# Will this change to a Trainium2 kernel pass its check?

The kernel runs 3 model parts in a row (gemma270, modernb, openelm) on the 8 cores of one Trainium2 chip. It is written with Tile and Bass and kept as a source tree under src/, which a build step joins into one file. The check builds it, runs it in the instruction-level simulator with the race detector on, and compares the outputs with a reference. The source before the change passes.

## The change

~~~diff
--- a/src/common/core.py
+++ b/src/common/core.py
@@ -18,6 +18,8 @@
             self.nc.vector.memset(self.tile("eps")[:, at : at + 1], value)
         at = self.columns[value]
         return self.tile("eps")[:, at : at + 1]
+    def gain_block(self, first, tiles, n):
+        return self.tile("gains")[:, first : first + tiles].unsqueeze(2).to_broadcast([128, tiles, n])
     def gain(self, row):
         return self.tile("gains")[:, row : row + 1]
 
--- a/src/common/norms.py
+++ b/src/common/norms.py
@@ -4,12 +4,16 @@
     for k in range(tiles):
         done = core.nc.tensor.matmul(out, ones[:], src[:, k, :], start=k == 0, stop=k == tiles - 1)
     return done
-def rstd(core, sums, n, eps, tag="rstd", bufs=2, out=None):
+def rstd(core, sums, n, eps, tag="rstd", bufs=2, out=None, plus=None):
     parts, size = sums.shape
     log = core.tmp("rstd_ln", [P, size], F32, bufs)
     if out is None:
         out = core.tmp(tag, [P, size], F32, bufs)
-    core.act(log[0:parts], sums, ACT.Ln, bias=core.eps(n * eps)[0:parts])
+    if plus is None:
+        core.act(log[0:parts], sums, ACT.Ln, bias=core.eps(n * eps)[0:parts])
+    else:
+        core.nc.vector.tensor_tensor(log[0:parts], sums, plus[:], ALU.add)
+        core.act(log[0:parts], log[0:parts], ACT.Ln)
     core.act(out[0:parts], log[0:parts], ACT.Exp, scale=-0.5)
     return out
 def squares(core, src, shape, tag="sq"):
--- a/src/common/stream.py
+++ b/src/common/stream.py
@@ -1,6 +1,6 @@
 from src.common.order import as_written
 RING = 6
-ROW = 256
+ROW = 512
 class Stream:
     def __init__(self, core):
         self.core = core
--- a/src/gemma270/ffn.py
+++ b/src/gemma270/ffn.py
@@ -1,12 +1,14 @@
-from src.common.hw import ACT, ALU, BF16, P
+from src.common.hw import ACT, ALU, BF16, F32, P
 from src.common.matmul import cols, project
-from src.gemma270.config import DIM_TILES, HIDDEN_BANKS, HIDDEN_TILES
-from src.gemma270.project import output_bank
+from src.gemma270.config import DIM_TILES, G_M2, HIDDEN_BANKS, HIDDEN_TILES
+from src.gemma270.project import add_normed, output_bank
 class Ffn:
     def __init__(self, core, i, g):
         self.core, self.i, self.g = core, i, g
         self.acc, self.sums = output_bank(core, g)
         self.last = None
+    def add(self):
+        add_normed(self.core, self.g, self.acc, self.sums, G_M2 + 5 * self.i, self.core.tile(f"g{self.i}.eps2{self.g.tag}"))
     def down(self, f):
         core, s, n = self.core, f"g{self.i}.", self.g.size
         hid, w = core.tile(s + "hid" + self.g.tag), core.stream[f"{s}w_down{f // 4}"]
@@ -15,15 +17,17 @@
             self.last = core.nc.tensor.matmul(self.acc[:, o, :], w[:, f % 4, cols(o)], hid[:, f, :], start=start, stop=stop, skip_group_check=True)
     def run(self, first, last):
         core, s, n, step = self.core, f"g{self.i}.", self.g.size, self.g.hidden_step
-        h, hid = core.tile(s + "h2" + self.g.tag), core.tile(s + "hid" + self.g.tag)
+        h, hid, r = (core.tile(s + t + self.g.tag) for t in ("h2", "hid", "r2"))
         for t in range(first, last, step):
             ps = core.arena.bank(HIDDEN_BANKS[t // step % 2], [step * 2 * n])[:, 0 : step * 2 * n].rearrange("p (f j n) -> p f j n", f=step, j=2)
             for f in range(step):
                 c, at = (t + f) // 4, cols((t + f) % 4)
                 project(core, ps[:, f, 0, :], core.stream[f"{s}w_gate{c}"], at, h, DIM_TILES)
                 project(core, ps[:, f, 1, :], core.stream[f"{s}w_up{c}"], at, h, DIM_TILES)
-            a = core.tmp("act", [P, step, n], BF16, 2)
-            core.act(a[:], ps[:, :, 0, :], ACT.Gelu_apprx_tanh)
+            a = core.tmp("act", [P, step, n], BF16)
+            gate = core.tmp("gate", [P, step, n], F32)
+            core.nc.vector.tensor_tensor(gate[:], ps[:, :, 0, :], r[:].unsqueeze(1).to_broadcast([P, step, n]), ALU.mult)
+            core.act(a[:], gate[:], ACT.Gelu_apprx_tanh)
             core.nc.vector.tensor_tensor(hid[:, t : t + step, :], a[:], ps[:, :, 1, :], ALU.mult)
             for f in range(t - step, t):
                 if f >= 0:
--- a/src/gemma270/plan.py
+++ b/src/gemma270/plan.py
@@ -3,7 +3,7 @@
 from src.common.stream import rows_of
 from src.gemma270.config import A, DIM_TILES, GROUPS, HIDDEN_TILES, LAYERS, TOKENS
 STAGES = ["g0.preA", "g0.preB", "g0.attA", "g0.outA", "g0.ffnA", "g0.attB", "g0.postA", "g1.preA", "g0.outB", "g0.ffnB"]
-STAGES += ["g1.attA", "g1.outA", "g1.preB", "g1.ffnA", "g1.attB", "g1.postA", "g1.outB", "g1.ffnB", "g1.postB"]
+STAGES += ["g1.attA", "g1.preB", "g1.outA", "g1.ffnA", "g1.attB", "g1.postA", "g1.outB", "g1.ffnB", "g1.postB"]
 def buffers():
     n = TOKENS
     b = [
@@ -35,6 +35,8 @@
                 Buf(s + "vals" + t, [g.key_tiles, 256], BF16, s + "pre" + t, s + "attB"),
                 Buf(s + "mix" + t, [2, 4, m], BF16, s + "att" + t, s + "out" + t),
                 Buf(s + "h2" + t, [DIM_TILES, m], BF16, s + "out" + t, s + end),
+                Buf(s + "r2" + t, [m], F32, s + "out" + t, s + end),
+                Buf(s + "eps2" + t, [m], F32, s + "out" + t, f"g{i}.postA" if g is A else "g1.postB" if i else "g1.preB"),
                 Buf(s + "hid" + t, [HIDDEN_TILES, m], BF16, s + "ffn" + t, s + end),
             ]
     return b
--- a/src/gemma270/project.py
+++ b/src/gemma270/project.py
@@ -8,14 +8,16 @@
     bank = core.arena.bank(g.out_bank, [DIM_TILES * n])
     own = g.sum_bank == g.out_bank
     return view(bank, DIM_TILES, n), bank[:, DIM_TILES * n : (DIM_TILES + 1) * n] if own else None
-def add_normed(core, g, ps, sums, first_gain):
+def add_normed(core, g, ps, sums, first_gain, plus=None):
     n, x, v = g.size, core.tile("g.x" + g.tag), core.nc.vector
-    sums = core.arena.bank(g.sum_bank, [n]) if sums is None else sums
-    r = norms.rms(core, sums, ps, DIM_TILES, n, DIM, EPS)
-    z = core.tmp("work_a", [P, DIM_TILES, n], F32)
-    v.tensor_tensor(z[:], ps, r[:].unsqueeze(1).to_broadcast([P, DIM_TILES, n]), ALU.mult)
-    for k in range(DIM_TILES):
-        v.scalar_tensor_tensor(x[:, k, :], z[:, k, :], core.gain(first_gain + k), x[:, k, :], ALU.mult, ALU.add)
+    shape = [P, DIM_TILES, n]
+    sums = core.arena.bank(g.sum_bank, [n])[:, 0:n] if sums is None else sums
+    norms.column_sums(core, sums, norms.squares(core, ps, [DIM_TILES, n]), DIM_TILES)
+    z = core.tmp("work_a", shape, F32)
+    v.tensor_tensor(z[:], ps, core.gain_block(first_gain, DIM_TILES, n), ALU.mult)
+    r = norms.rstd(core, sums, DIM, EPS, plus=plus)
+    v.tensor_tensor(z[:], z[:], r[:].unsqueeze(1).to_broadcast(shape), ALU.mult)
+    v.tensor_tensor(x[:], x[:], z[:], ALU.add)
 def project_out(core, i, g):
     s, n = f"g{i}.", g.size
     m, w = core.tile(s + "mix" + g.tag), core.stream[s + "w_o"]
@@ -23,7 +25,10 @@
     for o in range(DIM_TILES):
         chain(core, ps[:, o, :], [(w[:, 2 * a + e, cols(o)], m[:, e, a, :]) for a in range(4) for e in range(2)])
     add_normed(core, g, ps, sums, G_A2 + 5 * i)
-    x = core.tile("g.x" + g.tag)
-    r = norms.rms(core, core.arena.bank(g.sum_bank, [n]), x[:], DIM_TILES, n, DIM, EPS)
-    norms.scale_columns(core, core.tile(s + "h2" + g.tag), x, lambda t: core.gain(G_M + 5 * i + t), r, DIM_TILES)
+    x, h, r, plus = (core.tile(t + g.tag) for t in ("g.x", s + "h2", s + "r2", s + "eps2"))
+    core.nc.vector.tensor_tensor(h[:], x[:], core.gain_block(G_M + 5 * i, DIM_TILES, n), ALU.mult)
+    sums = core.arena.bank(g.sum_bank, [n])[:, 0:n]
+    norms.column_sums(core, sums, norms.squares(core, x[:], [DIM_TILES, n]), DIM_TILES)
+    norms.rstd(core, sums, DIM, EPS, out=r)
+    core.nc.vector.tensor_scalar(plus[:], sums, DIM * EPS, (DIM * EPS) ** 2, ALU.mult, ALU.add)
 
--- a/src/openelm/attend.py
+++ b/src/openelm/attend.py
@@ -1,7 +1,7 @@
 from src.common import softmax
 from src.common.arena import view
 from src.common.hw import ACT, ALU, BF16, F32, P
-from src.openelm.cache import couple, parts
+from src.openelm.cache import parts
 from src.openelm.config import COUPLES, KEY_PARTS, PAST, ROWS, SEQS, SLOTS
 def rows_of(tile, n, j=None):
     t = tile[:, j, :] if j is not None else tile[:]
@@ -31,13 +31,13 @@
     nc.scalar.copy(pt_new[:], new[0:SEQS, 0:ROWS])
     mix(core, pt, pt_new)
 def mix(core, pt, pt_new):
-    nc, past, v = core.nc, core.stream["o.v_past"], core.tile("o.v")
+    nc, vals, v = core.nc, core.tile("o.vals"), core.tile("o.v")
     ps = view(core.arena.bank(3, [COUPLES * 8]), COUPLES, 8)
     for n in range(COUPLES):
         k = parts(n)
         out = ps[0:k, n, 0 : 4 if n == 4 else 8]
         for j in range(SLOTS):
-            nc.tensor.matmul(out, couple(past, n, j), rows_of(pt, n, j), start=j == 0, stop=False)
+            nc.tensor.matmul(out, vals[:, n, j, 0:k], rows_of(pt, n, j), start=j == 0, stop=False)
         new = v[:, 0:128] if n < 3 else v[:, 128 : 128 + k]
         nc.tensor.matmul(out, new, rows_of(pt_new, n), start=False, stop=True)
     x, y = core.tile("o.mix_x"), core.tile("o.mix_y")
--- a/src/openelm/cache.py
+++ b/src/openelm/cache.py
@@ -1,15 +1,20 @@
 from src.common.arena import view
 from src.common.hw import BF16
 from src.openelm.config import COUPLES, KEY_PARTS, PAST, SLOTS
-def couple(tile, n, j):
-    return tile[:, n, j, 0 : parts(n)]
+PAIRS = [((c, 0), (c, 1)) for c in range(3)] + [((0, 2), (1, 2)), ((2, 2),)]
 def parts(n):
-    return 64 if n == 4 else 128
-def key_columns(core):
+    return 64 * len(PAIRS[n])
+def key_columns(core, n):
     nc, past, keys = core.nc, core.stream["o.k_past"], core.tile("o.keys")
-    for n in range(COUPLES):
-        ps = view(core.arena.bank(7, [1024], BF16), SLOTS, KEY_PARTS)
+    ps = view(core.arena.bank(7, [1024], BF16), SLOTS, KEY_PARTS)
+    for half, (c, k) in enumerate(PAIRS[n]):
         for j in range(SLOTS):
-            nc.tensor.transpose(ps[0 : parts(n), j, :], couple(past, n, j), core.tile("ident")[0:KEY_PARTS, 0:KEY_PARTS])
-        nc.vector.tensor_copy(keys[0 : parts(n), n, 0:PAST], ps[0 : parts(n)].rearrange("p j f -> p (j f)"))
+            out = ps[64 * half : 64 * half + 64, j, :]
+            nc.tensor.transpose(out, past[:, c, k, 64 * j : 64 * j + 64], core.tile("ident")[0:KEY_PARTS, 0:KEY_PARTS])
+    nc.vector.tensor_copy(keys[0 : parts(n), n, 0:PAST], ps[0 : parts(n)].rearrange("p j f -> p (j f)"))
+def value_rows(core):
+    past, vals = core.stream["o.v_past"], core.tile("o.vals")
+    for n, pairs in enumerate(PAIRS):
+        for half, (c, k) in enumerate(pairs):
+            core.nc.gpsimd.tensor_copy(vals[:, n, :, 64 * half : 64 * half + 64], past[:, c, k, :].rearrange("p (j e) -> p j e", j=SLOTS))
 
--- a/src/openelm/plan.py
+++ b/src/openelm/plan.py
@@ -6,6 +6,7 @@
 def buffers():
     return [
         Buf("o.keys", [COUPLES, PAST + 1], BF16, "o.cache", "o.att"),
+        Buf("o.vals", [COUPLES, 8, 128], BF16, "m.ffn", "o.att", parts=120),
         Buf("o.x", [6, SEQS], F32, "o.qkv", "o.out"),
         Buf("o.h", [DIM_TILES, SEQS], BF16, "o.qkv", "o.qkv"),
         Buf("o.qk", [8, SEQS], BF16, "o.qkv", "o.att"),
@@ -27,15 +28,8 @@
         Buf("o.y_rows", [1536], BF16, "end", "end", parts=ALL_SEQS),
     ]
 def cache(core):
-    loads = []
-    for n in ("k_past", "v_past"):
-        own = tokens.own(core, core.ins[f"openelm_{n}"].rearrange("(c r) k (p j) e -> r p c k j e", r=8, j=8))
-        low, high = slice(0, 64), slice(64, 128)
-        rows = slice(0, 120)
-        pieces = [((rows, c, slice(0, 8), half), own[:, c, k]) for c in range(3) for k, half in ((0, low), (1, high))]
-        pieces += [((rows, n, slice(0, 8), half), own[:, c, 2]) for c, n, half in ((0, 3, low), (1, 3, high), (2, 4, low))]
-        loads.append((f"o.{n}", pieces, [5, 8, 128], 120))
-    return loads
+    own = lambda n: tokens.own(core, core.ins[f"openelm_{n}"].rearrange("(c r) k (p j) e -> r p c k (j e)", r=8, j=8))
+    return [(f"o.{n}", [((slice(0, 120), c), own(n)[:, c]) for c in range(3)], [3, 3, 512], 120) for n in ("k_past", "v_past")]
 def weights(ins):
     w = lambda name: ins[f"openelm_{name}"][:, :]
     heads = w("w_o").rearrange("(k g e) n -> k e g n", k=3, g=4)
--- a/src/schedule.py
+++ b/src/schedule.py
@@ -8,7 +8,7 @@
 from src.gemma270.ffn import Ffn
 from src.modernb import attend as m_attend, config as m_config, ffn as m_ffn, load as m_load, output as m_output, plan as m_plan, project as m_project, qkv as m_qkv
 from src.openelm import attend as o_attend, cache as o_cache, config as o_config, ffn as o_ffn, output as o_output, plan as o_plan, project as o_project, qkv as o_qkv
-STAGES = ["load"] + g_plan.STAGES[:2] + ["late"] + g_plan.STAGES[2:]
+STAGES = ["load"] + g_plan.STAGES[:5] + ["late"] + g_plan.STAGES[5:]
 STAGES += ["o.cache", "m.qkv", "m.att", "m.out", "m.ffn", "o.qkv", "o.att", "o.out", "o.ffn", "end"]
 def buffers():
     shared = [
@@ -47,10 +47,11 @@
 def late_loads(core):
     rows = g_config.late_gains(core.ins) + m_config.gain_rows(core.ins) + o_config.gain_rows(core.ins)
     return [(core.tile("gain_rows2"), consts.gain_pieces(18, rows)), m_load.loads(core), consts.table_load(core)]
-def late(core):
+def late_gains(core):
     consts.gain_columns(core, core.tile("gain_rows2"), 18, 88)
     root = 640.0**0.5
     scale_gains(core, [(g_config.G_A2, 30, root, root), (m_config.G_A, 24, 768.0**0.5, 0.0), (o_config.G_M, 12, 1536.0**0.5, 0.0), (o_config.G_KN, 1, 8.0, 0.0)])
+def late_tables(core):
     consts.unpack_tables(core)
     m_load.to_columns(core)
     m_load.mask(core)
@@ -70,23 +71,27 @@
     with behind(core, turned, sent):
         g_load.mask(core)
     with behind(core, *last, sent):
-        late(core)
+        late_gains(core)
     ffn_b = None
     for i in range(2):
+        if i:
+            ffn_b.add()
         with behind(core, *([ffn_b.last] if i else [])):
             g_attend.attend(core, i, A)
+        if i:
+            g_qkv.keys_values(core, i, B)
         g_project.project_out(core, i, A)
         if i:
-            g_project.add_normed(core, B, ffn_b.acc, ffn_b.sums, g_config.G_M2 + 5 * (i - 1))
-            g_qkv.keys_values(core, i, B)
             g_qkv.queries(core, i, B)
         split = 0 if i else 8
         ffn_a = Ffn(core, i, A).run(0, split or 16)
-        with behind(core, *([ffn_a.last] if ffn_a.last else [])):
+        with behind(core, ffn_a.last):
+            if i == 0:
+                late_tables(core)
             g_attend.attend(core, i, B)
         if split:
             ffn_a.run(split, 16)
-        g_project.add_normed(core, A, ffn_a.acc, ffn_a.sums, g_config.G_M2 + 5 * i)
+        ffn_a.add()
         if i == 0:
             g_qkv.tables(core, 1)
             g_qkv.keys_values(core, 1, A)
@@ -95,7 +100,7 @@
             g_output.finish(core, A)
         g_project.project_out(core, i, B)
         ffn_b = Ffn(core, i, B).run(0, 16)
-    g_project.add_normed(core, B, ffn_b.acc, ffn_b.sums, g_config.G_M2 + 5)
+    ffn_b.add()
     g_output.finish(core, B)
     g_output.send(core, A, (4, 5))
     g_output.store(core, A)
@@ -106,15 +111,18 @@
     core.stream = Stream(core)
     begin(core)
     gemma(core)
-    o_cache.key_columns(core)
+    for n in range(5):
+        o_cache.key_columns(core, n)
+    weights = o_plan.weights(core.ins)
+    core.stream.run([*o_plan.cache(core)[1:], *weights[:1]])
     m_qkv.qkv(core)
-    weights = o_plan.weights(core.ins)
     core.stream.hold(core.tile("m.keys"), core.tile("m.vals"))
-    core.stream.run([*o_plan.cache(core)[1:], *weights])
+    core.stream.run(weights[1:])
     m_attend.attend(core)
     g_output.send(core, B, (0, 1))
     m_project.project_out(core)
     m_ffn.ffn(core)
+    o_cache.value_rows(core)
     o_qkv.take(core)
     o_qkv.qkv(core)
     m_output.send(core)
~~~

## Review

The diff moves the "late" stage behind g0.ffnA in STAGES of src/schedule.py and splits late into late_gains and late_tables, so tile lifetimes shift. Which buffers does src/schedule.py declare with stage names, and which of them name the stage late?

~~~text
$ cat -n src/schedule.py | sed -n '1,72p'
1	from src.common import consts, core as core_module
2	from src.common.arena import Arena, Buf
3	from src.common.hw import BF16, F32
4	from src.common.order import as_written, behind
5	from src.common.stream import Stream
6	from src.gemma270 import attend as g_attend, config as g_config, load as g_load, output as g_output, plan as g_plan, project as g_project, qkv as g_qkv
7	from src.gemma270.config import A, B
8	from src.gemma270.ffn import Ffn
9	from src.modernb import attend as m_attend, config as m_config, ffn as m_ffn, load as m_load, output as m_output, plan as m_plan, project as m_project, qkv as m_qkv
10	from src.openelm import attend as o_attend, cache as o_cache, config as o_config, ffn as o_ffn, output as o_output, plan as o_plan, project as o_project, qkv as o_qkv
11	STAGES = ["load"] + g_plan.STAGES[:2] + ["late"] + g_plan.STAGES[2:]
12	STAGES += ["o.cache", "m.qkv", "m.att", "m.out", "m.ffn", "o.qkv", "o.att", "o.out", "o.ffn", "end"]
13	def buffers():
14	    shared = [
15	        Buf("tables", [132], F32, "load", "late"),
16	        Buf("gain_rows", [128], BF16, "load", "load", parts=18),
17	        Buf("gain_rows2", [128], BF16, "load", "late", parts=70),
18	        Buf("gains", [88], F32, "load", "end"),
19	        Buf("ident", [128], BF16, "load", "end"),
20	        Buf("ones", [128], BF16, "load", "end"),
21	        Buf("head_ones", [128], BF16, "load", "end"),
22	        Buf("turn", [128], BF16, "late", "end"),
23	        Buf("owner", [4], BF16, "late", "end"),
24	        Buf("where", [2], F32, "load", "late"),
25	        Buf("eps", [8], F32, "load", "end"),
26	    ]
27	    return shared + g_plan.buffers() + m_plan.buffers() + o_plan.buffers()
28	def scale_gains(core, parts):
29	    g = core.tile("gains")
30	    for first, count, scale, shift in parts:
31	        consts.affine(core, g[:, first : first + count], g[:, first : first + count], scale, shift)
32	def begin(core):
33	    core.act.want("Exp")
34	    consts.make(core)
35	    x, turn = g_load.loads(core)
36	    gains = core.tile("gain_rows")
37	    for place, src in consts.gain_pieces(0, g_config.early_gains(core.ins)):
38	        core.nc.scalar.dma_start(out=gains[place], in_=src)
39	    consts.where(core)
40	    weights = g_plan.weights(core.ins, 0)
41	    core.stream.run([x, weights[0], turn, *weights[1:4], *late_loads(core)])
42	    g_load.x_to_columns(core)
43	    consts.gain_columns(core, gains, 0, 18)
44	    root = 640.0**0.5
45	    scale_gains(core, [(g_config.G_A, 10, root, root), (g_config.G_KN, 4, 16.0, 0.0)])
46	    g_load.turns_to_columns(core)
47	def late_loads(core):
48	    rows = g_config.late_gains(core.ins) + m_config.gain_rows(core.ins) + o_config.gain_rows(core.ins)
49	    return [(core.tile("gain_rows2"), consts.gain_pieces(18, rows)), m_load.loads(core), consts.table_load(core)]
50	def late(core):
51	    consts.gain_columns(core, core.tile("gain_rows2"), 18, 88)
52	    root = 640.0**0.5
53	    scale_gains(core, [(g_config.G_A2, 30, root, root), (m_config.G_A, 24, 768.0**0.5, 0.0), (o_config.G_M, 12, 1536.0**0.5, 0.0), (o_config.G_KN, 1, 8.0, 0.0)])
54	    consts.unpack_tables(core)
55	    m_load.to_columns(core)
56	    m_load.mask(core)
57	def gemma(core):
58	    keys, _ = o_plan.cache(core)
59	    first, rest = g_plan.weights(core.ins, 0)[4:6], g_plan.weights(core.ins, 0)[6:]
60	    g_qkv.tables(core, 0, "k", on_act=True)
61	    g_qkv.keys_values(core, 0, A)
62	    core.stream.run(first)
63	    core.stream.hold(core.tile("g0.keysA"), core.tile("g0.valsA"))
64	    core.stream.run([*rest, *g_plan.weights(core.ins, 1), keys, *m_plan.weights(core.ins)])
65	    sent, matmul = g_qkv.keys_values(core, 0, B)
66	    g_qkv.tables(core, 0, "q", on_act=True)
67	    with behind(core, matmul), as_written(core, "PE"):
68	        _, turned = g_qkv.queries(core, 0, A)
69	        last = g_qkv.queries(core, 0, B)
70	    with behind(core, turned, sent):
71	        g_load.mask(core)
72	    with behind(core, *last, sent):
~~~

Lines 11-27 show that tables, gain_rows2 and where live through late, and turn and owner begin at late; placement is not in those lines. The diff adds a m.ffn to o.att tile and src/schedule.py imports the arena. How does src/common/arena.py place tiles from these stage names?

~~~text
$ cat -n src/common/arena.py | sed -n '1,70p'
1	from src.common.hw import BANK_BYTES, BANK_F32, BF16, F32, P, width
2	SBUF_BYTES = 207 * 1024
3	SCRATCH_BYTES = 29 * 1024
4	class Buf:
5	    def __init__(self, name, shape, dtype, first, last, parts=P):
6	        self.name, self.shape, self.dtype, self.first, self.last, self.parts = name, list(shape), dtype, first, last, parts
7	        size = width(dtype)
8	        for n in shape:
9	            size *= n
10	        self.bytes = -(-size // 32) * 32
11	        self.offset = None
12	def lay_out(bufs, stages):
13	    order = {s: i for i, s in enumerate(stages)}
14	    top, done = 0, []
15	    for b in sorted(bufs, key=lambda b: -b.bytes):
16	        lo, hi = order[b.first], order[b.last]
17	        assert lo <= hi, b.name
18	        near = sorted((d for d in done if order[d.first] <= hi and order[d.last] >= lo), key=lambda d: d.offset)
19	        at = 0
20	        for d in near:
21	            if at + b.bytes <= d.offset:
22	                break
23	            at = max(at, d.offset + d.bytes)
24	        b.offset = at
25	        done.append(b)
26	        top = max(top, at + b.bytes)
27	    return top
28	class Arena:
29	    def __init__(self, tc, stack, bufs, stages):
30	        self.bufs = {b.name: b for b in bufs}
31	        assert len(self.bufs) == len(bufs)
32	        self.fixed = lay_out(bufs, stages)
33	        self.ring_bytes = (SBUF_BYTES - SCRATCH_BYTES - self.fixed) // 64 * 64
34	        print("bytes: fixed", self.fixed, "ring", self.ring_bytes)
35	        assert self.ring_bytes > 0
36	        self.sbuf = stack.enter_context(tc.sbuf_pool(name="arena", bufs=1))
37	        self.psum = stack.enter_context(tc.psum_pool(name="banks", bufs=1))
38	        self.at = 0
39	        self.count = 0
40	        self.tiles = {}
41	    def tile(self, name):
42	        if name not in self.tiles:
43	            b = self.bufs[name]
44	            self.tiles[name] = self.sbuf.tile([b.parts, *b.shape], b.dtype, name=f"a_{b.name}", tag=f"a_{b.name}", offset=b.offset)
45	        return self.tiles[name]
46	    def chunk(self, name, shape, dtype=BF16, parts=P):
47	        size = width(dtype)
48	        for n in shape:
49	            size *= n
50	        size = -(-size // 64) * 64
51	        if self.at + size > self.ring_bytes:
52	            self.at = 0
53	        at, self.at = self.at, self.at + size
54	        return self.sbuf.tile([parts, *shape], dtype, name=f"w_{name}", tag=f"w_{name}", offset=self.fixed + at)
55	    def bank(self, first, shape, dtype=F32, parts=P):
56	        size = width(dtype)
57	        for n in shape:
58	            size *= n
59	        banks = -(-size // BANK_BYTES)
60	        assert first + banks <= 8
61	        self.count += 1
62	        whole = self.psum.tile([P, banks * BANK_F32 * 4 // width(dtype)], dtype, name=f"b{first}_{self.count}", tag=f"b{first}_{self.count}", offset=first * BANK_BYTES)
63	        return whole
64	def view(tile, *dims, parts=P, start=0):
65	    n = 1
66	    for d in dims:
67	        n *= d
68	    flat = tile[0:parts, start : start + n]
69	    if len(dims) == 1:
70	        return flat
~~~

Lines 12-27 and 41-45 show that tiles can share bytes when their stage intervals do not meet, and that a tile is made when first named, so use outside its interval is the hazard. In src/schedule.py m_load.loads is called in late_loads and m_load.to_columns in late. Which tiles of modernb begin or end at late, and which stage names bound them?

~~~text
$ cat -n src/modernb/plan.py | sed -n '1,45p'
1	from src.common.arena import Buf
2	from src.common.hw import BF16, F32, I32
3	from src.common.stream import rows_of
4	from src.modernb.config import DIM_TILES, HIDDEN_TILES, TOKENS
5	def buffers():
6	    n = TOKENS
7	    return [
8	        Buf("m.turn_rows", [2, 4, 32], BF16, "late", "late", parts=n),
9	        Buf("m.turn_raw", [2, 32], BF16, "load", "late", parts=n),
10	        Buf("m.cos", [n], F32, "late", "m.qkv"),
11	        Buf("m.sin", [n], F32, "late", "m.qkv"),
12	        Buf("m.key_pos", [512], I32, "late", "late"),
13	        Buf("m.gap", [512], F32, "late", "late"),
14	        Buf("m.mask", [512], BF16, "late", "m.att"),
15	        Buf("m.x", [DIM_TILES, n], F32, "m.qkv", "m.ffn"),
16	        Buf("m.xb", [DIM_TILES, n], BF16, "m.qkv", "m.ffn"),
17	        Buf("m.h", [DIM_TILES, n], BF16, "m.qkv", "m.qkv"),
18	        Buf("m.k", [DIM_TILES, n], BF16, "m.qkv", "m.att"),
19	        Buf("m.v", [768], BF16, "m.qkv", "m.att", parts=n),
20	        Buf("m.q", [DIM_TILES, 2, n], BF16, "m.qkv", "m.att"),
21	        Buf("m.keys", [8, DIM_TILES, n], BF16, "m.qkv", "m.att"),
22	        Buf("m.vals", [4, 768], BF16, "m.qkv", "m.att"),
23	        Buf("m.mix", [DIM_TILES, n], BF16, "m.att", "m.out"),
24	        Buf("m.h2", [DIM_TILES, n], BF16, "m.out", "m.ffn"),
25	        Buf("m.hid", [HIDDEN_TILES, n], BF16, "m.ffn", "m.ffn"),
26	        Buf("m.y", [DIM_TILES, n], BF16, "m.ffn", "end"),
27	        Buf("m.y_rows", [768], BF16, "m.ffn", "end", parts=n),
28	    ]
29	def weights(ins):
30	    w = lambda name: ins[f"modernb_{name}"][:, :]
31	    return [
32	        ("m.w_k", rows_of(w("w_k"), 6), [6, 768]),
33	        ("m.w_v", rows_of(w("w_v"), 6), [6, 768]),
34	        ("m.w_q", rows_of(w("w_q"), 6), [6, 768]),
35	        ("m.w_o", rows_of(w("w_o"), 6), [6, 768]),
36	        ("m.w_gate", rows_of(w("w_gate"), 6), [6, 1152]),
37	        ("m.w_up", rows_of(w("w_up"), 6), [6, 1152]),
38	        ("m.w_down", rows_of(w("w_down"), 9), [9, 768]),
39	    ]
~~~

The arena lines answered how bytes are shared; the diff also adds r2 and eps2 to src/gemma270/plan.py and swaps g1.preB with g1.outA. Which intervals do the gemma tiles have there?

~~~text
$ cat -n src/gemma270/plan.py | sed -n '1,75p'
1	from src.common.arena import Buf
2	from src.common.hw import BF16, F32, I32
3	from src.common.stream import rows_of
4	from src.gemma270.config import A, DIM_TILES, GROUPS, HIDDEN_TILES, LAYERS, TOKENS
5	STAGES = ["g0.preA", "g0.preB", "g0.attA", "g0.outA", "g0.ffnA", "g0.attB", "g0.postA", "g1.preA", "g0.outB", "g0.ffnB"]
6	STAGES += ["g1.attA", "g1.outA", "g1.preB", "g1.ffnA", "g1.attB", "g1.postA", "g1.outB", "g1.ffnB", "g1.postB"]
7	def buffers():
8	    n = TOKENS
9	    b = [
10	        Buf("g.x_rows", [2, 640], BF16, "load", "load", parts=80),
11	        Buf("g.turn_rows", [2, 2, 128], BF16, "load", "load", parts=80),
12	        Buf("g.cos", [n], F32, "load", "g1.preA"),
13	        Buf("g.sin", [n], F32, "load", "g1.preA"),
14	        Buf("g.key_pos", [256], I32, "g0.preB", "g0.preB"),
15	        Buf("g.mask", [256], BF16, "g0.preB", "g1.attB"),
16	        Buf("g.y", [DIM_TILES, n], BF16, "g1.postA", "m.out"),
17	    ]
18	    for g in GROUPS:
19	        b.append(Buf("g.x" + g.tag, [DIM_TILES, g.size], F32, "load", "g1.post" + g.tag))
20	        b.append(Buf("g.y_rows" + g.tag, [2, 640], BF16, "g1.postA", "m.out", parts=g.size // 2))
21	    for i in range(LAYERS):
22	        for kind in ("qc", "qs", "kc", "ks"):
23	            b.append(Buf(f"g{i}.{kind}", [2, n], F32, f"g{i}.preA" if i == 0 else "g0.ffnA", f"g{i}.preB"))
24	        for g in GROUPS:
25	            s, t, m = f"g{i}.", g.tag, g.size
26	            end = "attB" if g is A else "ffnB"
27	            b += [
28	                Buf(s + "h" + t, [DIM_TILES, m], BF16, s + "pre" + t, s + "pre" + t),
29	                Buf(s + "k" + t, [2, m], BF16, s + "pre" + t, s + "att" + t),
30	                Buf(s + "v" + t, [256], BF16, s + "pre" + t, s + "att" + t, parts=m),
31	                Buf(s + "q" + t, [2, g.blocks, 4, 32], BF16, s + "pre" + t, s + "att" + t),
32	                Buf(s + "qsq" + t, [2, g.blocks, 4, 32], BF16, s + "pre" + t, s + "att" + t),
33	                Buf(s + "rq" + t, [g.blocks], F32, s + "att" + t, s + "att" + t),
34	                Buf(s + "keys" + t, [8, 2, m], BF16, s + "pre" + t, s + "attB"),
35	                Buf(s + "vals" + t, [g.key_tiles, 256], BF16, s + "pre" + t, s + "attB"),
36	                Buf(s + "mix" + t, [2, 4, m], BF16, s + "att" + t, s + "out" + t),
37	                Buf(s + "h2" + t, [DIM_TILES, m], BF16, s + "out" + t, s + end),
38	                Buf(s + "hid" + t, [HIDDEN_TILES, m], BF16, s + "ffn" + t, s + end),
39	            ]
40	    return b
41	def weights(ins, i):
42	    w = lambda name: ins[f"gemma270_{name}"][i]
43	    s = f"g{i}."
44	    loads = [
45	        (s + "w_k", rows_of(w("w_k"), 5), [5, 256]),
46	        (s + "w_v", rows_of(w("w_v"), 5), [5, 256]),
47	        (s + "w_q", rows_of(w("w_q"), 5), [5, 1024]),
48	        (s + "w_o", rows_of(w("w_o"), 8), [8, 640]),
49	    ]
50	    for c in range(4):
51	        cols = slice(512 * c, 512 * c + 512)
52	        loads.append((f"{s}w_gate{c}", rows_of(w("w_gate")[:, cols], 5), [5, 512]))
53	        loads.append((f"{s}w_up{c}", rows_of(w("w_up")[:, cols], 5), [5, 512]))
54	        loads.append((f"{s}w_down{c}", rows_of(w("w_down")[cols, :], 4), [4, 640]))
55	    return loads
~~~

Plan lines 28 and 23 bound g1.hB and the g1 tables by g1.preB, while the diff runs queries of B after project_out of A; modernb lines 8-14 bound late tiles. The late tables now run inside the open accumulation of ffn_a. Which PSUM banks does each module take, per every bank call in src?

~~~text
$ grep -rnE 'bank\(|_bank|BANKS|GROUPS|Group\(|TOKENS =|DIM_TILES =|HIDDEN_TILES =|tmp\(' src
src/modernb/norm.py:8:    sums = core.arena.bank(banks[0], [TOKENS])
src/modernb/norm.py:10:    mean = core.tmp("rstd_ln", [P, TOKENS], F32)
src/modernb/norm.py:12:    c = core.tmp("work_a", shape, F32)
src/modernb/norm.py:14:    r = norms.rms(core, core.arena.bank(banks[1], [TOKENS]), c[:], DIM_TILES, TOKENS, DIM, EPS)
src/modernb/config.py:1:TOKENS = 64
src/modernb/config.py:3:DIM_TILES = 6
src/modernb/config.py:5:HIDDEN_TILES = 9
src/modernb/output.py:7:    ps = view(core.arena.bank(7, [768], BF16), DIM_TILES, 128)
src/modernb/project.py:8:    ps = view(core.arena.bank(0, [384]), DIM_TILES, TOKENS)
src/modernb/ffn.py:9:        ps = view(core.arena.bank(3 + f % 4, [2 * TOKENS]), 2, TOKENS)
src/modernb/ffn.py:12:        g = core.tmp("act", [P, TOKENS], BF16)
src/modernb/ffn.py:15:    ps = view(core.arena.bank(0, [384]), DIM_TILES, TOKENS)
src/modernb/attend.py:8:    ps = core.arena.bank(a % 4, [512])
src/modernb/attend.py:15:    ps = view(core.arena.bank(4 + a % 2, [512], BF16), KEY_TILES, P)
src/modernb/attend.py:18:    pt = core.tmp("turned", [P, KEY_TILES, P], BF16)
src/modernb/attend.py:21:    ps = core.arena.bank(6 + a % 2, [P])
src/modernb/attend.py:30:        p = core.tmp("probs", [P, 512], BF16)
src/modernb/load.py:11:    ps = view(core.arena.bank(3, [2 * TOKENS], BF16), 2, TOKENS)
src/modernb/qkv.py:17:    ps = view(core.arena.bank(bank, [384]), DIM_TILES, TOKENS)
src/modernb/qkv.py:20:    x = core.tmp("m_raw", shape, BF16)
src/modernb/qkv.py:22:    ps2 = view(core.arena.bank(bank + 1, [384]), DIM_TILES, TOKENS)
src/modernb/qkv.py:24:    a, b = core.tmp("work_a", shape, F32), core.tmp("work_b", shape, F32)
src/modernb/qkv.py:41:        ps = core.arena.bank(2, [1024])
src/common/arena.py:55:    def bank(self, first, shape, dtype=F32, parts=P):
src/common/core.py:12:    def tmp(self, tag, shape, dtype, bufs=2):
src/common/consts.py:56:    ps = core.arena.bank(7, [n], BF16)
src/common/rope.py:10:    a = core.tmp("work_a", [P, 2, n], F32)
src/common/rope.py:11:    b = core.tmp("work_b", [P, 2, n], F32)
src/common/rope.py:21:    a = core.tmp("work_a", [P, heads, 2, n], F32)
src/common/rope.py:22:    b = core.tmp("work_b", [P, heads, 2, n], F32)
src/common/softmax.py:4:    tops = core.tmp("tops", [P, 4], F32, 3)
src/common/softmax.py:12:    shift = core.tmp("shift", [P, 1], F32, 3)[0:rows]
src/common/softmax.py:23:    totals = core.tmp("totals", [P, 4], F32, 3)
src/common/softmax.py:24:    inv = core.tmp("inv", [P, 1], F32, 3)
src/common/norms.py:9:    log = core.tmp("rstd_ln", [P, size], F32, bufs)
src/common/norms.py:11:        out = core.tmp(tag, [P, size], F32, bufs)
src/common/norms.py:16:    sq = core.tmp(tag, [P, *shape], BF16)
src/gemma270/config.py:2:DIM_TILES = 5
src/gemma270/config.py:6:HIDDEN_TILES = 16
src/gemma270/config.py:8:TOKENS = 160
(103 lines in all)
~~~

The printed lines of src/gemma270/plan.py left open which tiles queries reads. In src/schedule.py the diff places g_qkv.keys_values before and g_qkv.queries after project_out. Does queries in src/gemma270/qkv.py still name g1.hB, or a g1 table, after the g1.outA tiles are made?

~~~text
$ cat -n src/gemma270/qkv.py | sed -n '1,80p'
1	from src.common import exchange, norms, rope
2	from src.common.arena import view
3	from src.common.hw import ACT
4	from src.common.matmul import chain, cols, project
5	from src.common.order import as_written
6	from src.gemma270.config import DIM, DIM_TILES, EPS, G_A, G_KN, G_QN, HEAD, KEY_BANK, QUERY_BANKS, VALUE_BANK
7	def tables(core, i, kinds="kq", on_act=False):
8	    s = f"g{i}."
9	    cos, sin = core.tile("g.cos"), core.tile("g.sin")
10	    for kind in kinds:
11	        first = G_KN if kind == "k" else G_QN
12	        lo, hi = core.gain(first + 2 * i), core.gain(first + 2 * i + 1)
13	        rope.pair_tables(core, core.tile(f"{s}{kind}c"), core.tile(f"{s}{kind}s"), cos[:], sin[:], lo, hi, on_act)
14	def keys_values(core, i, g):
15	    s, n, w = f"g{i}.", g.size, core.stream
16	    x, h, k, v = (core.tile(t + g.tag) for t in ("g.x", s + "h", s + "k", s + "v"))
17	    all_keys, all_vals = core.tile(s + "keys" + g.tag), core.tile(s + "vals" + g.tag)
18	    with exchange.opened(core, [all_keys, all_vals], 2, stream=g.tag) as cc, as_written(core, "PE"):
19	        r = norms.rms(core, core.arena.bank(g.sum_bank, [n]), x[:], DIM_TILES, n, DIM, EPS)
20	        norms.scale_columns(core, h, x, lambda t: core.gain(G_A + 5 * i + t), r, DIM_TILES)
21	        ps = view(core.arena.bank(KEY_BANK, [2 * n]), 2, n)
22	        for e in range(2):
23	            project(core, ps[:, e, :], w[s + "w_k"], cols(e), h, DIM_TILES)
24	        ps_v = core.arena.bank(VALUE_BANK, [256])
25	        chain(core, ps_v[0:n, 0:256], [(h[:, d, :], w[s + "w_v"][:, d, :]) for d in range(DIM_TILES)])
26	        sums = core.arena.bank(g.sum_bank, [n])[:, 0:n]
27	        norm_sums = norms.column_sums(core, sums, norms.squares(core, ps, [2, n]), 2)
28	        r = norms.rstd(core, sums, HEAD, EPS)
29	        c, sn = (core.tile(f"{s}k{t}")[:, :, g.cols] for t in "cs")
30	        rope.turn_key(core, k, ps, c, sn, r, n)
31	        exchange.gather(core, cc, 0, [(all_keys[:].rearrange("p r e n -> p r (e n)"), k[:].rearrange("p e n -> p (e n)"), "R p f -> S p R f", None)], all_keys)
32	        core.nc.scalar.copy(v[:], ps_v[0:n, 0:256])
33	        exchange.gather(core, cc, 1, [(all_vals[:], v[:], "R (j i) e -> S (R i) j e", dict(i=16))], all_vals)
34	        return cc.last_trigger, norm_sums
35	def queries(core, i, g):
36	    s, n = f"g{i}.", g.size
37	    h, q, sq = (core.tile(s + t + g.tag) for t in ("h", "q", "qsq"))
38	    heads = 512 // (2 * n)
39	    c, sn = (core.tile(f"{s}q{x}")[:, :, g.cols] for x in "cs")
40	    for j, first in enumerate(range(0, 4, heads)):
41	        ps = core.arena.bank(QUERY_BANKS[j], [heads * 2 * n])[:, 0 : heads * 2 * n].rearrange("p (h e n) -> p h e n", h=heads, e=2)
42	        for a in range(heads):
43	            for e in range(2):
44	                done = project(core, ps[:, a, e, :], core.stream[s + "w_q"], cols(2 * (first + a) + e), h, DIM_TILES)
45	        part = slice(first, first + heads)
46	        rows = lambda t, e: t[:, e, :, part, :].rearrange("p b h q -> p h b q")
47	        for e in range(2):
48	            core.nc.scalar.activation(rows(sq, e), ps[:, :, e, :].rearrange("p h (b q) -> p h b q", q=32), ACT.Square)
49	        turned = rope.turn_queries(core, lambda e: rows(q, e), ps, c, sn, heads, n)
50	    return done, turned
51	def row_scales(core, i, g):
52	    s = f"g{i}."
53	    sq = core.tile(s + "qsq" + g.tag)
54	    sums = core.arena.bank(g.sum_bank, [g.blocks])
55	    for b in range(g.blocks):
56	        flat = lambda e: sq[:, e, b].rearrange("p h q -> p (h q)")
57	        chain(core, sums[:, b : b + 1], [(flat(e), core.tile("ones")[:, 0:1]) for e in range(2)])
58	    norms.rstd(core, sums[:, 0 : g.blocks], HEAD, EPS, out=core.tile(s + "rq" + g.tag))
~~~

The qkv lines answered yes: queries reads hB (line 37) and qc, qs (line 39) after the g1.outA tiles. The bank output showed modernb/load.py bank 3 and consts.py bank 7, but not the gemma banks. Which group sizes and banks does src/gemma270/config.py set, so that offsets can be computed and bank 3 compared with the open accumulator?

~~~text
$ cat -n src/gemma270/config.py | sed -n '1,50p'
1	LAYERS = 2
2	DIM_TILES = 5
3	DIM = 640
4	HEADS = 4
5	HEAD = 256
6	HIDDEN_TILES = 16
7	EPS = 1e-6
8	TOKENS = 160
9	class Group:
10	    def __init__(self, tag, first, size, hidden_step, **banks):
11	        self.tag, self.first, self.size = tag, first, size
12	        self.cols = slice(first, first + size)
13	        self.blocks = size // 32
14	        self.first_block = first // 32
15	        self.key_tiles = size // 16
16	        self.hidden_step = hidden_step
17	        self.score_banks, self.turn_banks, self.mix_bank = banks["scores"], banks["turn"], banks["mix"]
18	        self.out_bank, self.sum_bank = banks["out"], banks["sums"]
19	A = Group("A", 0, 64, 4, scores=(4, 5), turn=(0, 7), mix=6, out=3, sums=3)
20	B = Group("B", 64, 96, 2, scores=(4, 5, 6, 7), turn=(0, 1), mix=2, out=2, sums=1)
21	GROUPS = (A, B)
22	HIDDEN_BANKS = (0, 1)
23	KEY_BANK, VALUE_BANK, QUERY_BANKS = 4, 5, (6, 7)
24	G_A, G_QN, G_KN, G_A2, G_M, G_M2 = 0, 10, 14, 18, 28, 38
25	def gain_row(ins, name, first, count):
26	    return ins[f"gemma270_{name}"].rearrange("l (k p) -> (l k) p", p=128), first, count, 1
27	def early_gains(ins):
28	    return [gain_row(ins, *x) for x in (("g_a", G_A, 10), ("g_kn", G_KN, 4), ("g_qn", G_QN, 4))]
29	def late_gains(ins):
30	    return [gain_row(ins, *x) for x in (("g_a2", G_A2, 10), ("g_m", G_M, 10), ("g_m2", G_M2, 10))]
~~~

The arena sorts tiles by bytes over the whole list, so the openelm tiles count as well, and the diff adds o.vals there and loads o.v_past before m_qkv. Which sizes, intervals and weights does src/openelm/plan.py give?

~~~text
$ cat -n src/openelm/plan.py | sed -n '1,65p'
1	from src.common import tokens
2	from src.common.arena import Buf
3	from src.common.hw import BF16, F32
4	from src.common.stream import rows_of
5	from src.openelm.config import ALL_SEQS, COUPLES, DIM_TILES, PAST, ROWS, SEQS
6	def buffers():
7	    return [
8	        Buf("o.keys", [COUPLES, PAST + 1], BF16, "o.cache", "o.att"),
9	        Buf("o.x", [6, SEQS], F32, "o.qkv", "o.out"),
10	        Buf("o.h", [DIM_TILES, SEQS], BF16, "o.qkv", "o.qkv"),
11	        Buf("o.qk", [8, SEQS], BF16, "o.qkv", "o.att"),
12	        Buf("o.q", [COUPLES * ROWS], BF16, "o.qkv", "o.att"),
13	        Buf("o.v", [256], BF16, "o.qkv", "o.att", parts=SEQS),
14	        Buf("o.p", [PAST + 1], BF16, "o.att", "o.att", parts=ROWS),
15	        Buf("o.pt", [8, ROWS], BF16, "o.att", "o.att", parts=120),
16	        Buf("o.pt_new", [ROWS], BF16, "o.att", "o.att", parts=SEQS),
17	        Buf("o.mix_x", [4, SEQS], BF16, "o.att", "o.out"),
18	        Buf("o.mix_y", [4, SEQS], BF16, "o.att", "o.out", parts=64),
19	        Buf("o.x2", [DIM_TILES * SEQS], F32, "o.out", "o.ffn"),
20	        Buf("o.h2", [DIM_TILES * SEQS], BF16, "o.out", "o.ffn"),
21	        Buf("o.x2_all", [8, DIM_TILES * SEQS], F32, "o.out", "end"),
22	        Buf("o.h2_all", [8, DIM_TILES * SEQS], BF16, "o.out", "o.ffn"),
23	        Buf("o.hid", [4, ALL_SEQS], BF16, "o.ffn", "o.ffn"),
24	        Buf("o.part", [DIM_TILES * ALL_SEQS], BF16, "o.ffn", "end"),
25	        Buf("o.parts", [8, DIM_TILES * ALL_SEQS], BF16, "o.ffn", "end"),
26	        Buf("o.y", [DIM_TILES, ALL_SEQS], BF16, "end", "end"),
27	        Buf("o.y_rows", [1536], BF16, "end", "end", parts=ALL_SEQS),
28	    ]
29	def cache(core):
30	    loads = []
31	    for n in ("k_past", "v_past"):
32	        own = tokens.own(core, core.ins[f"openelm_{n}"].rearrange("(c r) k (p j) e -> r p c k j e", r=8, j=8))
33	        low, high = slice(0, 64), slice(64, 128)
34	        rows = slice(0, 120)
35	        pieces = [((rows, c, slice(0, 8), half), own[:, c, k]) for c in range(3) for k, half in ((0, low), (1, high))]
36	        pieces += [((rows, n, slice(0, 8), half), own[:, c, 2]) for c, n, half in ((0, 3, low), (1, 3, high), (2, 4, low))]
37	        loads.append((f"o.{n}", pieces, [5, 8, 128], 120))
38	    return loads
39	def weights(ins):
40	    w = lambda name: ins[f"openelm_{name}"][:, :]
41	    heads = w("w_o").rearrange("(k g e) n -> k e g n", k=3, g=4)
42	    down = w("w_down")
43	    low, high = slice(0, 64), slice(64, 128)
44	    return [
45	        ("o.w_q", rows_of(w("w_q"), 12), [12, 768]),
46	        ("o.w_k", rows_of(w("w_k"), 12), [12, 192]),
47	        ("o.w_v", rows_of(w("w_v"), 12), [12, 192]),
48	        ("o.w_ox", [((low,), heads[0]), ((high,), heads[1])], [4, 1536]),
49	        ("o.w_oy", [((low,), heads[2])], [4, 1536]),
50	        ("o.w_gate", rows_of(w("w_gate"), 12), [12, 448]),
51	        ("o.w_up", rows_of(w("w_up"), 12), [12, 448]),
52	        ("o.w_down", [((slice(0, 128), slice(0, 3)), rows_of(down[0:384], 3)), ((low, 3), down[384:448])], [4, 1536]),
53	    ]
~~~

Printed lines did not show what ROW governs; the diff doubles ROW and splits the last run around hold. When does src/common/stream.py make a chunk tile and issue its load?

~~~text
$ cat -n src/common/stream.py | sed -n '1,60p'
1	from src.common.order import as_written
2	RING = 6
3	ROW = 256
4	class Stream:
5	    def __init__(self, core):
6	        self.core = core
7	        self.tiles = {}
8	        self.sems = [core.tc.alloc_semaphore(f"load{i}") for i in range(RING)]
9	        self.count = 0
10	        self.held = []
11	    def into(self, tile, pieces):
12	        nc = self.core.nc
13	        pieces = [cut for place, src in pieces for cut in short_rows(tile[place], src)]
14	        sem = self.sems[self.count % RING]
15	        self.count += 1
16	        with self.core.tc.tile_critical(name=f"load{self.count}", done={(sem, 16 * len(pieces)): [tile]}):
17	            if self.held:
18	                nc.sync.keepalive_nop([nc.sync.lower_ap(t[:]) for t in self.held])
19	                self.held = []
20	            for dst, src in pieces:
21	                nc.sync.dma_start(out=dst, in_=src).then_inc(sem, 16)
22	    def load(self, name, source, shape, parts=128):
23	        t = self.core.arena.chunk(name, shape, parts=parts)
24	        self.into(t, source if isinstance(source, list) else [((slice(0, parts),), source)])
25	        self.tiles[name] = t
26	    def run(self, loads):
27	        with as_written(self.core, "SP"):
28	            for x in loads:
29	                self.into(*x) if len(x) == 2 else self.load(*x)
30	    def hold(self, *tiles):
31	        self.held += tiles
32	    def __getitem__(self, name):
33	        return self.tiles[name]
34	def short_rows(dst, src):
35	    n = src.shape[-1]
36	    if n < 2 * ROW:
37	        return [(dst, src)]
38	    at = lambda t, c: t[(*[slice(None)] * (len(t.shape) - 1), slice(c, min(c + ROW, n)))]
39	    return [(at(dst, c), at(src, c)) for c in range(0, n, ROW)]
40	def rows_of(ap, tiles):
41	    return ap.rearrange("(k p) n -> p k n", k=tiles)
~~~

Gemma config line 19 puts A's accumulator in bank 3, which modernb/load.py line 11 also takes; stream.py lines 23-29 make chunks when run is called, in ring order. Old and new tile then share bytes. Which library lines or pages say what Tile does when an older overlapping tile is accessed later?

~~~text
$ grep -rnE '[Oo]verlapping tile|overlapping .*(alloc|slot|offset)|(access|use|read|written|used).{0,30}after.{0,20}releas|released tile|already (been )?released|[Dd]eadlock' docs
(library or docs, not printed)
~~~

Among the grep's hits, lines 62 and 206 of docs/trainium-docs/programming-models/02-tile.md both speak of a deadlock at the compile. Around line 62, what happens when separate instructions use an old tile after its replacement was made, as bank 3 would?

~~~text
$ cat -n docs/trainium-docs/programming-models/02-tile.md | sed -n '44,86p'
(library or docs, not printed)
~~~

Line 48 of 02-tile.md answered for tiles placed by offset: before a tile is first written, Tile waits for the last use of whatever tiles were written there before it, so bank 3 defers the new writer until add of A. In src/modernb/load.py, which tiles, scratch and engines do to_columns and mask use?

~~~text
$ cat -n src/modernb/load.py | sed -n '1,45p'
1	from src.common import tokens
2	from src.common.arena import view
3	from src.common.hw import ALU, BF16, NEG
4	from src.modernb.config import TOKENS, WINDOW
5	def loads(core):
6	    own = lambda name: tokens.own(core, core.ins[f"modernb_{name}"].rearrange("(i r) f -> r i f", r=8))
7	    return core.tile("m.turn_raw"), [((slice(0, TOKENS), j), own(name)) for j, name in enumerate(("cos", "sin"))]
8	def to_columns(core):
9	    turn, nc = core.tile("m.turn_rows"), core.nc
10	    nc.gpsimd.tensor_copy(turn[:], core.tile("m.turn_raw")[:].unsqueeze(2).to_broadcast([TOKENS, 2, 4, 32]))
11	    ps = view(core.arena.bank(3, [2 * TOKENS], BF16), 2, TOKENS)
12	    for j, name in enumerate(("m.cos", "m.sin")):
13	        nc.tensor.transpose(ps[:, j, :], turn[:, j].rearrange("p c f -> p (c f)"), core.tile("ident")[0:TOKENS, 0:TOKENS])
14	    for j, name in enumerate(("m.cos", "m.sin")):
15	        nc.vector.tensor_copy(core.tile(name)[:], ps[:, j, :])
16	def mask(core):
17	    nc = core.nc
18	    pos, gap, out = core.tile("m.key_pos"), core.tile("m.gap"), core.tile("m.mask")
19	    nc.gpsimd.iota(pos[:], [[128, 4], [1, 8], [8, 16]], base=0, channel_multiplier=0)
20	    nc.vector.tensor_scalar(gap[:], pos[:], core.tile("where")[:, 1:2], None, ALU.subtract)
21	    nc.vector.scalar_tensor_tensor(gap[:], gap[:], -1.0, gap[:], ALU.mult, ALU.max)
22	    nc.vector.tensor_scalar(out[:], gap[:], float(WINDOW), NEG, ALU.is_gt, ALU.mult)
~~~

The load.py lines answered: to_columns uses bank 3 on PE (13) and vector (15), mask uses no bank, and neither uses scratch. No wait of attend of B on those transposes was found from the computed offsets, although attend itself was not opened. Does the check agree that the deferred bank 3 use and the SBUF sharing stay free of a cycle?

## Verdict

1. The change runs late_tables inside the first A feed-forward, swaps g1.preB and g1.outA, applies r2 to the gate values and eps2 in the norm after the feed-forward, and copies the openelm values.
2. Weighs most: A accumulates in bank 3 (gemma270/config.py:19), and to_columns takes bank 3 (modernb/load.py:11) before the second half. Before, late ran ahead of that accumulator. Tile now holds the transposes until the add of A. A cycle could form if attend of B waited on them. By arena.py:12-27, m.turn_rows lands at 31264-31776, g0.mixB at 12288-13824 and g0.rqB likely at 13824, both on m.key_pos (12288-14336), which mask reads without a bank. No cycle.
3. queries of B now follows project_out of A, past g1.preB. g1.hB lies at 11264-12224, the g1 tables at 22656-27776, g1.h2A at 15360-16000; nothing is shared. g1.r2A likely starts at 20352.
4. g0.eps2B lies at 15360-15744 under g1.h2A; its read, ffn_b.add, comes first, so the write waits.
5. Ring: m weights 78336, keys 9216, values 9216 and o.w_q 18432 bytes make 115200, likely within the ring.
6. Algebra: plus equals DIM*EPS*(sum+DIM*EPS), which is the epsilon divided by the squared scale.
7. Open: scratch for gate, transposes to partitions 64-127, tokens.own with the new shape, and orders inside attend. None of these was read; they are weighed as smaller.

Forecast: passes.

## The check

~~~text
tile_stack_gemma270_modernb_openelm.py: 41 modules, 1382 lines
Relative error of output 0 in the simulator: 5.274e-03
Relative error of output 1 in the simulator: 6.055e-03
Relative error of output 2 in the simulator: 6.312e-03
1 passed
~~~

## What the pass rests on

The run answered that the kernel passes, so no cycle formed. In src/schedule.py the changed line 11 sets late behind g0.ffnA; with late back behind g0.preB, the arena rule would place m.key_pos on the bytes of g0.hidA. Which tiles and banks does src/gemma270/attend.py need before its banks 0 and 1 are free for the later hidden tiles?

~~~text
$ cat -n src/gemma270/attend.py | sed -n '1,70p'
1	from src.common import softmax
2	from src.common.arena import view
3	from src.common.hw import BF16, P
4	from src.common.matmul import chain
5	from src.gemma270.config import A, B
6	from src.gemma270.qkv import row_scales
7	BANK_KEYS = 512
8	def key_tile(j):
9	    return (A, j) if j < A.key_tiles else (B, j - A.key_tiles)
10	def scores(core, i, g, b):
11	    s = f"g{i}."
12	    q = core.tile(s + "q" + g.tag)[:, :, b - g.first_block]
13	    n = 256 * (b + 1)
14	    out = []
15	    for first in range(0, n, BANK_KEYS):
16	        size = min(BANK_KEYS, n - first)
17	        masked = first + size == n
18	        owner, j = key_tile(first // P)
19	        keys = core.tile(s + "keys" + owner.tag)
20	        pick = lambda e: keys[:, :, e, 16 * j : 16 * j + size // 8].rearrange("p r (j i) -> p j r i", i=16)
21	        ps = core.arena.bank(g.score_banks[core.scores % len(g.score_banks)], [size])
22	        core.scores += 1
23	        for e in range(2):
24	            core.nc.tensor.matmul(ps[:, 0:size], q[:, e].rearrange("p h q -> p (h q)"), pick(e), start=e == 0, stop=e == 1 and not masked)
25	        if masked:
26	            core.nc.tensor.matmul(ps[:, size - 256 : size], core.tile("ident")[:], core.tile("g.mask")[:], start=False, stop=True)
27	        out.append(ps[:, 0:size])
28	    return out
29	def mix(core, i, g, b, p):
30	    nc, s = core.nc, f"g{i}."
31	    tiles = 2 * (b + 1)
32	    pt = core.tmp("turned", [P, 10, P], BF16)
33	    for first in range(0, tiles, 4):
34	        size = min(4, tiles - first)
35	        ps = view(core.arena.bank(g.turn_banks[core.turns % 2], [512], BF16), 4, P)
36	        for j in range(size):
37	            nc.tensor.transpose(ps[:, j, :], p[:, (first + j) * P : (first + j + 1) * P], core.tile("ident")[:])
38	        copy = nc.vector.tensor_copy if core.turns % 2 else nc.scalar.copy
39	        copy(pt[:, first : first + size, :], ps[:, 0:size, :])
40	        core.turns += 1
41	    ps = view(core.arena.bank(g.mix_bank, [256]), 2, P)
42	    for e in range(2):
43	        pairs = []
44	        for j in range(tiles):
45	            owner, t = key_tile(j)
46	            pairs.append((core.tile(s + "vals" + owner.tag)[:, t, e * P : (e + 1) * P], pt[:, j, :]))
47	        chain(core, ps[:, e, :], pairs)
48	    first = 32 * (b - g.first_block)
49	    out = core.tile(s + "mix" + g.tag)[:, :, :, first : first + 32]
50	    copy = nc.vector.tensor_copy if b % 2 else nc.scalar.copy
51	    copy(out, ps.rearrange("p e (h q) -> p e h q", h=4))
52	def attend(core, i, g):
53	    row_scales(core, i, g)
54	    core.turns = core.scores = 0
55	    waiting = None
56	    rq = core.tile(f"g{i}.rq{g.tag}")
57	    for b in range(g.first_block, g.first_block + g.blocks):
58	        parts = scores(core, i, g, b)
59	        p = core.tmp("probs", [P, 1280], BF16)
60	        outs = [p[:, BANK_KEYS * c : BANK_KEYS * c + x.shape[1]] for c, x in enumerate(parts)]
61	        inv = softmax.exponentials(core, outs, parts, rq[:, b - g.first_block : b - g.first_block + 1])
62	        softmax.normalize(core, outs, inv)
63	        if waiting:
64	            mix(core, i, g, *waiting)
65	        waiting = (b, p)
66	    mix(core, i, g, *waiting)
~~~

The attend lines answered: banks 0 and 1 in B serve the turns (35) and rqB stands upstream (56-61). By the arena rule, late behind g0.preB would place both tables and g0.h2A at 27200, since late no longer meets g0.outA. Where is the tile tables written and last read, and from which function?

~~~text
$ grep -rnE 'tile\("(tables|where|turn|owner|gain_rows2)"\)|def (unpack_tables|table_load|where|make)' src
src/modernb/load.py:20:    nc.vector.tensor_scalar(gap[:], pos[:], core.tile("where")[:, 1:2], None, ALU.subtract)
src/modernb/qkv.py:23:    nc.tensor.matmul(ps2.rearrange("p k n -> p (k n)"), core.tile("turn")[:], x[:].rearrange("p k n -> p (k n)"), start=True, stop=True)
src/schedule.py:49:    return [(core.tile("gain_rows2"), consts.gain_pieces(18, rows)), m_load.loads(core), consts.table_load(core)]
src/schedule.py:51:    consts.gain_columns(core, core.tile("gain_rows2"), 18, 88)
src/common/consts.py:26:def make(core):
src/common/consts.py:37:def where(core):
src/common/consts.py:39:    core.nc.gpsimd.dma_start(out=core.tile("where")[:], in_=tokens.own(core, table[:, :, :], core.pool_pid))
src/common/consts.py:40:def table_load(core):
src/common/consts.py:42:    return core.tile("tables"), [((slice(0, P),), table[:, :])]
src/common/consts.py:43:def unpack_tables(core):
src/common/consts.py:44:    raw = core.tile("tables")
src/common/consts.py:45:    core.nc.vector.tensor_copy(core.tile("turn")[:], raw[:, 0:P])
src/common/consts.py:46:    core.nc.vector.tensor_copy(core.tile("owner")[:], raw[:, P : P + 4])
src/gemma270/load.py:32:    nc.vector.tensor_scalar(out[:], pos[:], core.tile("where")[:, 0:1], NEG, ALU.is_gt, ALU.mult)
src/openelm/attend.py:24:    nc.vector.tensor_scalar(own[0:ROWS], core.tile("owner")[0:ROWS, 0:SEQS], p[:, PAST : PAST + 1], None, ALU.mult)
src/openelm/qkv.py:45:    nc.tensor.matmul(turned[:, 0:24], core.tile("turn")[:], x[:], start=True, stop=True)
~~~

The grep shows tables handed to its load at consts.py:42 and read at consts.py:44-46, with src/schedule.py naming consts.table_load in late_loads. The moved call stands behind ffn_a.last. What does behind in src/common/order.py make each instruction inside wait for?

~~~text
$ cat -n src/common/order.py | sed -n '1,40p'
1	from contextlib import ExitStack, contextmanager
2	from concourse import mybir
3	def ins_of(x):
4	    return getattr(x, "ins", x)
5	def after(core, later, *earlier):
6	    info = mybir.DependencyInfo(mybir.DependencyClass.NoSync, mybir.DependencyReason.DATA)
7	    for e in earlier:
8	        core.tc.add_manual_dep(ins_of(later), ins_of(e).name, info, reason="order set by hand")
9	def as_written(core, *engines):
10	    names = {"PE": mybir.EngineType.PE, "DVE": mybir.EngineType.DVE, "ACT": mybir.EngineType.Activation, "Pool": mybir.EngineType.Pool, "SP": mybir.EngineType.SP}
11	    return core.tc.manual_schedule(engines={names[e] for e in engines})
12	@contextmanager
13	def behind(core, *earlier):
14	    with ExitStack() as stack:
15	        for e in earlier:
16	            stack.enter_context(core.tc.issue_after(ins_of(e)))
17	        yield
~~~

The lines answered: consts.py 40-46 load tables and last read it in unpack_tables, and order.py 12-17 puts the block under tc.issue_after of the named instruction; whether that binds every engine those lines do not show. Does placing late before g0.attA again, with late_tables still behind ffn_a.last, close a cycle through the bytes of tables?

The place of late behind g0.ffnA keeps tables live through g0.outA and g0.ffnA, so arena.py gives its bytes to no tile of those stages. With late behind g0.preB, the size rule likely puts tables and g0.h2A both at 27200. The write of g0.h2A then waits for the last read of tables in unpack_tables, which stands inside the block behind ffn_a.last; if that block holds the read back, a cycle closes, since that matmul needs g0.h2A. Tile's scheduler should stop at the build with tile slots waiting for ever.

~~~diff
--- a/src/schedule.py
+++ b/src/schedule.py
@@ -8,7 +8,7 @@
 from src.gemma270.ffn import Ffn
 from src.modernb import attend as m_attend, config as m_config, ffn as m_ffn, load as m_load, output as m_output, plan as m_plan, project as m_project, qkv as m_qkv
 from src.openelm import attend as o_attend, cache as o_cache, config as o_config, ffn as o_ffn, output as o_output, plan as o_plan, project as o_project, qkv as o_qkv
-STAGES = ["load"] + g_plan.STAGES[:5] + ["late"] + g_plan.STAGES[5:]
+STAGES = ["load"] + g_plan.STAGES[:2] + ["late"] + g_plan.STAGES[2:]
 STAGES += ["o.cache", "m.qkv", "m.att", "m.out", "m.ffn", "o.qkv", "o.att", "o.out", "o.ffn", "end"]
 def buffers():
     shared = [
~~~

A deadlock at the build is likely: the scheduler should report tile slots that are never released, likely with the slot of g0.h2A waiting for tables, and the simulator should not start.

~~~text
tile_stack_gemma270_modernb_openelm.py: 41 modules, 1382 lines
E   concourse.bass_interp.DeadlockException: Deadlock detected!
E   Tile a_g1.qc_1328 (needed by I-1330, InstTensorScalarPtr from src/common/rope.py:7) is waiting for a slot of tag 'a_g1.qc' (without tag= or offset=, a tile's tag is its name) of pool 'arena' (bufs=1); live tiles on the bytes of that tag's free slots: a_m.turn_rows_958.
E   Tile a_g1.keysA_1337 (needed by I-1339, InstRemoteDMABroadcastHostgenTriggerAnt from src/common/exchange.py:5) is waiting for a slot of tag 'a_g1.keysA' (without tag= or offset=, a tile's tag is its name) of pool 'arena' (bufs=1); live tiles on the bytes of that tag's free slots: a_g0.keysA_239.
E   Tile a_g1.valsA_1338 (needed by I-1339, InstRemoteDMABroadcastHostgenTriggerAnt from src/common/exchange.py:5) is waiting for a slot of tag 'a_g1.valsA' (without tag= or offset=, a tile's tag is its name) of pool 'arena' (bufs=1); live tiles on the bytes of that tag's free slots: a_g0.valsA_240.
E   Tile w_o.v_past_3052 (needed by I-4568, InstRemoteWaitInc from src/common/stream.py:16) is waiting for a slot of tag 'w_o.v_past' (without tag= or offset=, a tile's tag is its name) of pool 'arena' (bufs=1); live tiles on the bytes of that tag's free slots: w_g1.w_down0_403, w_g1.w_up0_398.
E   Tile w_g1.w_gate3_438 (needed by I-4513, InstRemoteWaitInc from src/common/stream.py:16) is waiting for a slot of tag 'w_g1.w_gate3' (without tag= or offset=, a tile's tag is its name) of pool 'arena' (bufs=1); live tiles on the bytes of that tag's free slots: w_g0.w_o_155.
E   Tile a_g0.h2A_823 (needed by I-826, InstTensorTensor from src/gemma270/project.py:29) is waiting for a slot of tag 'a_g0.h2A' (without tag= or offset=, a tile's tag is its name) of pool 'arena' (bufs=1); live tiles on the bytes of that tag's free slots: a_where_123.
E   If tiles on the same bytes must be live at the same time, give one of them other bytes, for example with offset= or a larger ring window.
Core 0 deadlocked waiting for tile slot a_g1.qc_1328 (space=SB, bytes=163840, tag=Some("a_g1.qc_arena_95")) in I-1330
Core 0 deadlocked waiting for tile slot a_g1.qc_1328 (space=SB, bytes=163840, tag=Some("a_g1.qc_arena_95")) in I-1332
Core 0 deadlocked waiting for tile slot a_g1.keysA_1337 (space=SB, bytes=262144, tag=Some("a_g1.keysA_arena_95")) in I-1339
Core 0 deadlocked waiting for tile slot a_g1.valsA_1338 (space=SB, bytes=262144, tag=Some("a_g1.valsA_arena_95")) in I-1339
Core 0 deadlocked waiting for tile slot w_o.v_past_3052 (space=SB, bytes=1179648, tag=Some("w_o.v_past_arena_95")) in I-4568
Core 0 deadlocked waiting for tile slot w_g1.w_gate3_438 (space=SB, bytes=655360, tag=Some("w_g1.w_gate3_arena_95")) in I-4513
Core 0 deadlocked waiting for tile slot a_g0.h2A_823 (space=SB, bytes=81920, tag=Some("a_g0.h2A_arena_95")) in I-826
(cores stuck: [0]; every core's waits and its program are in check.log)
1 failed
~~~

## Why

With late behind g0.ffnA, the interval of the tile where covers g0.outA, so arena.py gives its bytes to no tile of that stage; this version passed. With late back behind g0.preB and the calls unchanged, the build deadlocked: g0.h2A, written at src/gemma270/project.py line 29, waited for bytes on which where, not the guessed tables, was live. late_tables, called after project_out of A, reads where at src/modernb/load.py line 20. That read also takes m.key_pos, likely on g0.hidA, which needs g0.h2A; this would close the cycle. The printed messages do not name this link, and the patch moved every interval that names late.

In these runs the build held where the interval of where reached its last read, and failed where it ended before g0.outA while that read was called after project_out of A.

Read before the verdict: src/schedule.py:1-72, src/common/arena.py:1-70, src/modernb/plan.py:1-45, src/gemma270/plan.py:1-75, src/gemma270/qkv.py:1-80, src/gemma270/config.py:1-50, src/openelm/plan.py:1-65, src/common/stream.py:1-60, docs/trainium-docs/programming-models/02-tile.md:44-86, src/modernb/load.py:1-45.
